# Will this change to a Trainium2 kernel pass its check?

The kernel runs 3 model parts in a row (pe, gru, lumina) on the 8 cores of one Trainium2 chip. It is written with Tile and Bass and kept as a source tree under src/, which a build step joins into one file. The check builds it, runs it in the instruction-level simulator with the race detector on, and compares the outputs with a reference. The source before the change passes.

## The change

~~~diff
--- a/src/pe/attention.py
+++ b/src/pe/attention.py
@@ -1,6 +1,5 @@
 from concourse import mybir
 from src.common import attend
-from src.common.warm import warm
 from src.pe import config as c
 AF = mybir.ActivationFunctionType
 BLOCKS = (512, 768, 1024, 0, 256)
@@ -18,10 +17,8 @@
     b, i, (at, w) = p // 6, p % 6 // 3, CHUNKS[p % 3]
     u = use(p)
     s.mx.wait(nc.tensor, u - 1)
-    if p == 0:
-        s.ht.wait(nc.tensor, 10)
-        s.qb.wait(nc.tensor, 6)
-        s.vv.wait(nc.tensor, 5)
+    s.ht.wait(nc.tensor, 10)
+    s.qb.wait(nc.tensor, 5)
     s.ro.wait(nc.tensor, 12 if b else 10)
     q = slice(128 * tile(b, i), 128 * tile(b, i) + 128)
     for h, x in enumerate(AB):
@@ -58,6 +55,8 @@
     s.ex.wait(nc.tensor, n - 1)
     if n == 0:
         s.t1.wait(nc.tensor, 6)
+        s.qb.wait(nc.tensor, 6)
+        s.vv.wait(nc.tensor, 5)
         s.fr.wait(nc.tensor, 6)
     q = slice(BLOCKS[b], BLOCKS[b] + Q)
     for kt in range(2):
@@ -103,10 +102,7 @@
         s.nd.up(attend.weigh(nc, out, cut(ps), cut(rc)))
 def programs(nc, a, t, k, s):
     n_blocks = len(BLOCKS)
-    pairs = iter(range(6 * n_blocks))
-    for _ in range(6):
-        score_pair(nc, a, t, s, next(pairs))
-        warm(nc, a, t, 3)
+    pairs = iter(range(6, 6 * n_blocks))
     turn_maxima(nc, a, t, k, s, 0)
     scores(nc, a, t, s, 0)
     for n in range(PER * n_blocks):
@@ -126,7 +122,9 @@
         if n % PER == PER - 1:
             invert(nc, a, t, s, n // PER)
     for b in range(n_blocks):
-        for p in range(6 * b, 6 * b + 6):
+        if b == 0:
+            negate(nc, t, s, 0)
+        for p in range(6 * b, 6 * b + 6) if b else ():
             max_pair(nc, a, t, s, p)
             if p % 6 == 3:
                 negate(nc, t, s, 2 * b)
--- a/src/pe/front.py
+++ b/src/pe/front.py
@@ -3,10 +3,11 @@
 from src.lumina import load as l_load
 from src.pe import attention, ln_a, load, proj, qkv
 from src.pe import config as c
-PE = """H12 T0 H3 T1 H2 B K0 T2 Q0 T3 V0 c0 c1 T4 c2 V1 c3 T5 c4 c5 K1 k0 T6 Q1 q0 T7 V2 k1 T8 q1 V3 T9 K2 Q2
-        k2 V4 q2"""
-ACT = "W T0 T1 B K0 D0 T2 Q0 D1 T3 V0 c0 c1 T4 c2 V1 c3 T5 c4 c5 K1 T6 Q1 T7 V2 T8 V3 T9 K2 Q2 V4"
-DVE = "S0 G0 S1 N0 G1 A W S2 N1 G2 S3 N2 G3 S4 N3 G4 S5 N4 G5 S6 N5 G6 S7 N6 G7 S8 N7 G8 S9 N8 G9 k0 q0 N9 k1 q1 k2 q2"
+PE = """H12 T0 H3 T1 H2 B K0 T2 Q0 T3 V0 c0 c1 T4 c2 c3 T5 c4 c5 K1 k0 T6 Q1 q0 T7 V1 k1 T8 q1 T9 K2 k2
+        P0 V2 P1 V3 P2 Q2 P3 V4 q2 P4 h2 P5 h2"""
+ACT = "W T0 T1 B K0 D0 T2 Q0 D1 T3 V0 c0 c1 T4 c2 c3 T5 c4 c5 K1 T6 Q1 T7 V1 T8 T9 K2 V2 V3 Q2 V4"
+DVE = """S0 G0 S1 N0 G1 A W S2 N1 G2 S3 N2 G3 S4 N3 G4 S5 N4 G5 S6 N5 G6 S7 N6 G7 S8 N7 G8 S9 N8 G9 k0 q0 N9 k1 q1 k2
+         M0 M1 M2 M3 q2 M4 M5"""
 UNIT = {"K": lambda g: 2 * g, "Q": lambda g: 2 * g + 1}
 def steps(order):
     for step in order.split():
@@ -28,10 +29,13 @@
                 ln_a.transpose(nc, a, t, k, s, i)
             elif op == "B":
                 ln_a.biases(nc, a, t, s, stream, tk)
-            elif op == "H":
+            elif op in "Hh":
+                s.vv.wait(nc.tensor, 5 if op == "h" else 0)
                 warm(nc, a, t, i, 6)
             elif op == "c":
                 qkv.table_block(nc, a, t, k, s, i)
+            elif op == "P":
+                attention.score_pair(nc, a, t, s, i)
             elif op == "V":
                 qkv.values(nc, a, t, s, i)
             elif op in "KQ":
@@ -60,6 +64,8 @@
                 ln_a.aggregate(nc, t, s, i)
             elif op == "N":
                 ln_a.normalize(nc, t, s, i)
+            elif op == "M":
+                attention.max_pair(nc, a, t, s, i)
             elif op == "A":
                 ln_a.gain(nc, t, s, stream, tk)
             elif op == "W":
~~~

## Review

The diff moves score_pair and max_pair of pairs 0 to 5 from attention.programs into the step lists of front.py, and shifts the waits on s.qb and s.vv. This read of src/pe/attention.py starts from the hunks: which tiles, PSUM banks and semaphores do score_pair, max_pair, negate and turn_maxima use?

~~~text
$ cat -n src/pe/attention.py | sed -n '1,80p'
1	from concourse import mybir
2	from src.common import attend
3	from src.common.warm import warm
4	from src.pe import config as c
5	AF = mybir.ActivationFunctionType
6	BLOCKS = (512, 768, 1024, 0, 256)
7	Q, PER = 256, 5
8	CHUNKS = ((0, 512), (512, 512), (1024, 256))
9	SPREAD = ((1, 0), (1, 0), (1, 1), (1, 1), (0, 0))
10	AB = ("A", "B")
11	def head(h):
12	    return slice(64 * h, 64 * h + 64)
13	def tile(b, i):
14	    return BLOCKS[b] // 128 + i
15	def use(p):
16	    return 2 * p + p // 6
17	def score_pair(nc, a, t, s, p):
18	    b, i, (at, w) = p // 6, p % 6 // 3, CHUNKS[p % 3]
19	    u = use(p)
20	    s.mx.wait(nc.tensor, u - 1)
21	    if p == 0:
22	        s.ht.wait(nc.tensor, 10)
23	        s.qb.wait(nc.tensor, 6)
24	        s.vv.wait(nc.tensor, 5)
25	    s.ro.wait(nc.tensor, 12 if b else 10)
26	    q = slice(128 * tile(b, i), 128 * tile(b, i) + 128)
27	    for h, x in enumerate(AB):
28	        last = nc.tensor.matmul(a.bank((u + h) % 3, w), lhsT=t["Q" + x][head(h), q], rhs=t["K" + x][head(h), at : at + w], start=True, stop=True)
29	    s.s.up(last)
30	def max_pair(nc, a, t, s, p):
31	    s.s.wait(nc.vector, p + 1)
32	    i = p // 3
33	    for h in range(2):
34	        s.mx.up(attend.maxima(nc, a.bank((use(p) + h) % 3, CHUNKS[p % 3][1]), t["mx"][:, i % 2, h, p % 3 : p % 3 + 1]))
35	def negate(nc, t, s, i):
36	    s.mx.wait(nc.vector, use(3 * i + 2) + 2)
37	    s.nm.up(attend.negate(nc, t["mx"][:, i % 2, :, :], t["nmx"][:, tile(i // 2, i % 2), :]))
38	def turn_maxima(nc, a, t, k, s, b):
39	    u = use(6 * b + 5) + 2
40	    s.mx.wait(nc.tensor, u - 2)
41	    s.nm.wait(nc.tensor, 2 * b + 2)
42	    for i in range(2):
43	        for h in range(2):
44	            row = slice(64 - 64 * h, 65 - 64 * h)
45	            last = nc.tensor.transpose(a.bank_bf(u % 3, 128, rows=row, at=128 * i), t["nmx"][:, tile(b, i), h : h + 1], k.ident)
46	    s.nt.up(last)
47	def store_maxima(nc, a, t, s, b):
48	    u = use(6 * b + 5) + 2
49	    s.nt.wait(nc.vector, b + 1)
50	    s.fr.wait(nc.vector, 6)
51	    for h, x in enumerate(AB):
52	        row = slice(64 - 64 * h, 65 - 64 * h)
53	        last = nc.vector.tensor_copy(t["Q" + x][row, BLOCKS[b] : BLOCKS[b] + Q], a.bank_bf(u % 3, 256, rows=row))
54	    s.mx.up(last)
55	def scores(nc, a, t, s, n):
56	    b, pair = n // PER, 4 + 2 * (n % 2)
57	    s.mx.wait(nc.tensor, use(6 * b + 5) + 3)
58	    s.ex.wait(nc.tensor, n - 1)
59	    if n == 0:
60	        s.t1.wait(nc.tensor, 6)
61	        s.fr.wait(nc.tensor, 6)
62	    q = slice(BLOCKS[b], BLOCKS[b] + Q)
63	    for kt in range(2):
64	        j = 2 * (n % PER) + kt
65	        for h, x in enumerate(AB):
66	            last = nc.tensor.matmul(a.bank(pair + h, Q, at=Q * kt), lhsT=t["K" + x][:, 128 * j : 128 * j + 128], rhs=t["Q" + x][:, q], start=True, stop=True)
67	    s.st2.up(last)
68	def exponentials(nc, a, t, s, n):
69	    s.st2.wait(nc.scalar, n + 1)
70	    s.po.wait(nc.scalar, n - 2)
71	    s.ex.up(nc.scalar.activation(t["PT"][:, n % 3, :], a.bank(4 + 2 * (n % 2), 1024), AF.Exp, scale=c.SCALE))
72	def weigh(nc, a, t, s, n):
73	    b = n // PER
74	    s.ex.wait(nc.tensor, n + 1)
75	    if n % PER == 0:
76	        s.nd.wait(nc.tensor, 2 * b)
77	    for kt in range(2):
78	        j = 2 * (n % PER) + kt
79	        for h in range(2):
80	            last = nc.tensor.matmul(a.bank(3, Q, at=Q * h), lhsT=t["V"][:, j, 64 * h : 64 * h + 128], rhs=t["PT"][:, n % 3, 512 * h + Q * kt : 512 * h + Q * kt + Q],
~~~

Score_pair writes PSUM banks (u+h)%3, reads QA, QB, KA and KB, and waits on mx, ht, qb and ro; pairs 0 to 2 read Q columns 512 to 639, pairs 3 to 5 columns 640 to 767. From the hunk lines of front.py: how does each engine run its step list, and what do h, P and M do beside the others?

~~~text
$ cat -n src/pe/front.py | sed -n '1,80p'
1	from src.common.sems import sems
2	from src.common.warm import warm
3	from src.lumina import load as l_load
4	from src.pe import attention, ln_a, load, proj, qkv
5	from src.pe import config as c
6	PE = """H12 T0 H3 T1 H2 B K0 T2 Q0 T3 V0 c0 c1 T4 c2 V1 c3 T5 c4 c5 K1 k0 T6 Q1 q0 T7 V2 k1 T8 q1 V3 T9 K2 Q2
7	        k2 V4 q2"""
8	ACT = "W T0 T1 B K0 D0 T2 Q0 D1 T3 V0 c0 c1 T4 c2 V1 c3 T5 c4 c5 K1 T6 Q1 T7 V2 T8 V3 T9 K2 Q2 V4"
9	DVE = "S0 G0 S1 N0 G1 A W S2 N1 G2 S3 N2 G3 S4 N3 G4 S5 N4 G5 S6 N5 G6 S7 N6 G7 S8 N7 G8 S9 N8 G9 k0 q0 N9 k1 q1 k2 q2"
10	UNIT = {"K": lambda g: 2 * g, "Q": lambda g: 2 * g + 1}
11	def steps(order):
12	    for step in order.split():
13	        yield step[0], int(step[1:] or 0)
14	def section(tc, a, t, k, ins, stream):
15	    nc = tc.nc
16	    s = sems(tc, "pf", "vt vec bm be ws st ag ve rs hr tr ht cd ct cs pj qb rt t1 qc ro fr pv vv s mx nm nt st2 ex po ln rc nd pp wo fin")
17	    done = {}
18	    a.used.clear()
19	    with tc.tile_critical(name="pe_front", done=done):
20	        tk = load.first(nc, t, ins, stream)
21	        nc.scalar.preload_act_table_set("natural_log_exp_and_others")
22	        tk |= load.second(nc, t, ins, stream, tk)
23	        for i in range(c.TILES):
24	            ln_a.rstd(nc, t, k, s, i)
25	        qkv.frame(nc, t, s)
26	        for op, i in steps(PE):
27	            if op == "T":
28	                ln_a.transpose(nc, a, t, k, s, i)
29	            elif op == "B":
30	                ln_a.biases(nc, a, t, s, stream, tk)
31	            elif op == "H":
32	                warm(nc, a, t, i, 6)
33	            elif op == "c":
34	                qkv.table_block(nc, a, t, k, s, i)
35	            elif op == "V":
36	                qkv.values(nc, a, t, s, i)
37	            elif op in "KQ":
38	                qkv.project(nc, a, t, s, UNIT[op](i))
39	            else:
40	                qkv.rotate(nc, a, t, k, s, UNIT[op.upper()](i))
41	        for op, i in steps(ACT):
42	            if op == "D":
43	                qkv.duplicate(nc, t, s, stream, tk, i)
44	            elif op == "W":
45	                ln_a.scale_weights(nc, t, s, stream, tk, nc.scalar, range(3))
46	            elif op == "T":
47	                ln_a.evacuate(nc, a, t, s, i)
48	            elif op == "B":
49	                ln_a.store_biases(nc, a, t, s, stream, tk)
50	            elif op == "c":
51	                qkv.store_block(nc, a, t, s, i)
52	            elif op == "V":
53	                qkv.store_values(nc, a, t, s, i)
54	            else:
55	                qkv.add_bias(nc, a, t, s, UNIT[op](i))
56	        for op, i in steps(DVE):
57	            if op == "S":
58	                ln_a.stats(nc, t, s, stream, tk, i)
59	            elif op == "G":
60	                ln_a.aggregate(nc, t, s, i)
61	            elif op == "N":
62	                ln_a.normalize(nc, t, s, i)
63	            elif op == "A":
64	                ln_a.gain(nc, t, s, stream, tk)
65	            elif op == "W":
66	                ln_a.scale_weights(nc, t, s, stream, tk, nc.vector, range(3, 8))
67	            else:
68	                qkv.combine(nc, a, t, s, UNIT[op.upper()](i))
69	        attention.programs(nc, a, t, k, s)
70	        s.vv.wait(nc.sync, 5)
71	        s.ro.wait(nc.sync, 12)
72	        tk["w_down"] = load.down(nc, t, ins, stream, 1)
73	        tk |= l_load.modulation(nc, t, ins, stream)
74	        proj.fold_scale(nc, t, s, stream, tk)
75	        for eng in (nc.vector, nc.scalar, nc.tensor, nc.gpsimd):
76	            s.fin.up(eng.drain(fusable=True))
77	        done[(s.fin.sem, 4)] = a.touched()
78	    return tk
~~~

The engines run the PE, ACT and DVE lists inside one tile_critical; h, P and M reach warm, score_pair and max_pair. Qkv.values, project, rotate and combine are called from this file. Question: which PSUM banks, tiles and counts do they use in src/pe/qkv.py?

~~~text
$ cat -n src/pe/qkv.py | sed -n '1,80p'
1	from concourse import mybir
2	from src.common import rope
3	from src.pe import config as c
4	AF = mybir.ActivationFunctionType
5	ALU = mybir.AluOpType
6	def unit(m):
7	    at, n = c.GROUPS[m // 2]
8	    return (0 if m % 2 else 1), at, n, ("QA", "QB") if m % 2 else ("KA", "KB")
9	def frame(nc, t, s):
10	    s.rs.wait(nc.gpsimd, c.TILES)
11	    jobs = [(name, slice(half, half + 64), 0.0) for name, half in (("QA", 64), ("QB", 0), ("KA", 64), ("KB", 0))]
12	    for name, rows, value in jobs + [("KA", slice(64, 65), 1.0), ("KB", slice(0, 1), 1.0)]:
13	        s.fr.wait(nc.gpsimd, s.fr.n)
14	        s.fr.up(nc.gpsimd.memset(t[name][rows, :], value))
15	def duplicate(nc, t, s, stream, tk, j):
16	    for ticket in tk["cs"][3 * j : 3 * j + 3]:
17	        stream.need(nc.scalar, ticket)
18	    for h in range(2):
19	        s.cd.up(rope.duplicate(nc, t["csrow"], t["csdup"], c.TILES, j, h))
20	def block(x):
21	    return x // 3, *((0, 4, 0), (512, 4, 4), (1024, 2, 8))[x % 3]
22	def table_block(nc, a, t, k, s, x):
23	    j, at, w, tile = block(x)
24	    s.cd.wait(nc.tensor, 2 * j + 2)
25	    s.cs.wait(nc.tensor, x - 1)
26	    for n in range(w):
27	        last = rope.transpose(nc, t["csdup"], j, tile + n, w, n, k.ident, a.bank(4 + x % 2, 128 * w))
28	    s.ct.up(last)
29	def store_block(nc, a, t, s, x):
30	    j, at, w, _ = block(x)
31	    s.ct.wait(nc.scalar, x + 1)
32	    s.cs.up(nc.scalar.copy(t[("cosT", "sinT")[j]][:, at : at + 128 * w], a.bank(4 + x % 2, 128 * w)))
33	def project(nc, a, t, s, m):
34	    col, at, n, _ = unit(m)
35	    s.ws.wait(nc.tensor, 8)
36	    s.ht.wait(nc.tensor, (at + n) // 128)
37	    s.qb.wait(nc.tensor, m - 1)
38	    ps = a.bank(2 + m % 2, n)
39	    for ch in range(c.K):
40	        last = nc.tensor.matmul(ps, lhsT=t["wqkv"][:, col, ch, :], rhs=t["hT"][:, ch, at : at + n], start=ch == 0, stop=ch == c.K - 1)
41	    s.pj.up(last)
42	def add_bias(nc, a, t, s, m):
43	    col, at, n, _ = unit(m)
44	    s.be.wait(nc.scalar, 2)
45	    s.pj.wait(nc.scalar, m + 1)
46	    s.qb.up(nc.scalar.activation(t["qk0"][:, col, at : at + n], a.bank(2 + m % 2, n), AF.Identity, bias=t["beff"][:, col : col + 1]))
47	def rotate(nc, a, t, k, s, m):
48	    col, at, n, _ = unit(m)
49	    s.qb.wait(nc.tensor, m + 1)
50	    s.cs.wait(nc.tensor, 6)
51	    s.t1.wait(nc.tensor, m - 1)
52	    s.rt.up(nc.tensor.matmul(a.bank(4 + m % 2, n), lhsT=k.rot, rhs=t["qk0"][:, col, at : at + n], start=True, stop=True))
53	def combine(nc, a, t, s, m):
54	    col, at, n, names = unit(m)
55	    cols = slice(at, at + n)
56	    q, tmp = t["qk0"][:, col, cols], t["rope_tmp"][:, m % 2, 0:n]
57	    s.cs.wait(nc.vector, 6)
58	    s.rt.wait(nc.vector, m + 1)
59	    s.t1.up(nc.vector.tensor_tensor(out=tmp, in0=a.bank(4 + m % 2, n), in1=t["sinT"][:, cols], op=ALU.mult))
60	    s.qc.up(nc.vector.tensor_tensor(out=q, in0=q, in1=t["cosT"][:, cols], op=ALU.mult))
61	    s.qc.wait(nc.vector, m + 1)
62	    for h, name in enumerate(names):
63	        rows = slice(64 * h, 64 * h + 64)
64	        s.ro.up(nc.vector.tensor_tensor(out=t[name][rows, cols], in0=q[rows], in1=tmp[rows], op=ALU.add))
65	def values(nc, a, t, s, v):
66	    s.ws.wait(nc.tensor, 8)
67	    s.ht.wait(nc.tensor, 2 * v + 2)
68	    s.be.wait(nc.tensor, 3)
69	    s.vv.wait(nc.tensor, v - 1)
70	    for i in range(2):
71	        ps = a.bank(6 + v % 2, 128, at=128 * i)
72	        for ch in range(c.K):
73	            nc.tensor.matmul(ps, lhsT=t["hT"][:, ch, 128 * (2 * v + i) : 128 * (2 * v + i) + 128], rhs=t["wqkv"][:, 2, ch, :], start=ch == 0, stop=False)
74	        last = nc.tensor.matmul(ps, lhsT=t["ones"][0:1, :], rhs=t["bvrow"][:, :], start=False, stop=True)
75	    s.pv.up(last)
76	def store_values(nc, a, t, s, v):
77	    s.pv.wait(nc.scalar, v + 1)
78	    out = t["V"][:, 2 * v : 2 * v + 2, :].rearrange("p n (x d) -> p n x d", x=3)[:, :, 0::2, :]
79	    s.vv.up(nc.scalar.copy(out, a.bank(6 + v % 2, 256).rearrange("p (n x d) -> p n x d", n=2, x=2)))
~~~

Those lines put project m in bank 2+m%2, rotate m in 4+m%2 and values v in 6+v%2, so K2 meets the score banks in bank 2 and the h step's bank argument 6 meets V4's bank 6. Next, the name warm from both hunks: which tile does it read, which bank does it write, and does it signal anything?

~~~text
$ cat -n src/common/warm.py | sed -n '1,20p'
1	def warm(nc, a, t, n, bank=7, times=4):
2	    ones = t["ones"][:, :].unsqueeze(1).broadcast_to([128, times, 128])
3	    for _ in range(n):
4	        last = nc.tensor.matmul(a.bank(bank, 128 * times).rearrange("p (n c) -> p n c", n=times), lhsT=t["ones"][:, :], rhs=ones, start=True, stop=True)
5	    return last
~~~

From the import of sems in src/pe/front.py line 1: how do wait and up count, what does a wait on 0 or a negative number do, and is a repeated wait emitted again?

~~~text
$ cat -n src/common/sems.py | sed -n '1,60p'
1	class Sem:
2	    def __init__(self, tc, name):
3	        self.sem = tc.alloc_semaphore(name)
4	        self.n = 0
5	        self.seen = {}
6	    def up(self, inst, by=1):
7	        inst.then_inc(self.sem, by)
8	        self.n += by
9	        return self.n
10	    def wait(self, engine, value):
11	        key = str(engine.engine)
12	        if value > self.seen.get(key, 0):
13	            engine.wait_ge(self.sem, value)
14	            self.seen[key] = value
15	def sems(tc, prefix, names):
16	    space = type("Sems", (), {})()
17	    for name in names.split():
18	        setattr(space, name, Sem(tc, f"{prefix}_{name}"))
19	    return space
~~~

Warm reads the ones tile and writes 512 columns of its bank, 7 by default and 6 for H and h; it signals nothing. Sem.wait drops values not above the last one seen by that engine, so 0 emits nothing. From max_pair's tile mx: where are mx, nmx, qk0, rope_tmp and hT placed, and could mx share bytes?

~~~text
$ grep -rnE '"(mx|nmx|rope_tmp|qk0|hT|ones|PT|QA|KA|bvrow)"|def bank|def touched|overlay|alias' src
src/pe/plan.py:4:    "hT": ("A", 20480, (128, 8, 1280), BF),
src/pe/plan.py:10:    "qk0": ("A", 57344, (128, 2, 1280), BF),
src/pe/plan.py:24:    "mx": ("D", 3776, (128, 2, 2, 3), F32),
src/pe/plan.py:28:    "QA": ("D", 9216, (128, 1280), BF),
src/pe/plan.py:30:    "KA": ("D", 28160, (128, 1280), BF),
src/pe/plan.py:33:    "bvrow": ("D", 18176, (1, 128), BF),
src/pe/plan.py:35:    "rope_tmp": ("D", 32768, (128, 2, 512), BF),
src/pe/plan.py:36:    "PT": ("D", 19456, (128, 3, 1024), BF),
src/pe/plan.py:37:    "nmx": ("D", 25600, (128, 10, 2), BF),
src/pe/plan.py:50:    "ones": ("D", 64000, (128, 128), BF),
src/pe/ln_a.py:20:    s.bm.up(pe.matmul(row, lhsT=t["ones"][0:1, 0:1], rhs=t["bvraw"][:, :], start=False, stop=True))
src/pe/ln_a.py:27:    s.be.up(nc.scalar.copy(t["bvrow"][:, :], a.bank(7, 128, rows=slice(0, 1), at=64)))
src/pe/ln_a.py:63:    s.ht.up(nc.scalar.copy(t["hT"][:, :, 128 * i : 128 * i + 128], ps))
src/pe/attention.py:34:        s.mx.up(attend.maxima(nc, a.bank((use(p) + h) % 3, CHUNKS[p % 3][1]), t["mx"][:, i % 2, h, p % 3 : p % 3 + 1]))
src/pe/attention.py:37:    s.nm.up(attend.negate(nc, t["mx"][:, i % 2, :, :], t["nmx"][:, tile(i // 2, i % 2), :]))
src/pe/attention.py:45:            last = nc.tensor.transpose(a.bank_bf(u % 3, 128, rows=row, at=128 * i), t["nmx"][:, tile(b, i), h : h + 1], k.ident)
src/pe/attention.py:71:    s.ex.up(nc.scalar.activation(t["PT"][:, n % 3, :], a.bank(4 + 2 * (n % 2), 1024), AF.Exp, scale=c.SCALE))
src/pe/attention.py:80:            last = nc.tensor.matmul(a.bank(3, Q, at=Q * h), lhsT=t["V"][:, j, 64 * h : 64 * h + 128], rhs=t["PT"][:, n % 3, 512 * h + Q * kt : 512 * h + Q * kt + Q],
src/pe/qkv.py:8:    return (0 if m % 2 else 1), at, n, ("QA", "QB") if m % 2 else ("KA", "KB")
src/pe/qkv.py:11:    jobs = [(name, slice(half, half + 64), 0.0) for name, half in (("QA", 64), ("QB", 0), ("KA", 64), ("KB", 0))]
src/pe/qkv.py:12:    for name, rows, value in jobs + [("KA", slice(64, 65), 1.0), ("KB", slice(0, 1), 1.0)]:
src/pe/qkv.py:40:        last = nc.tensor.matmul(ps, lhsT=t["wqkv"][:, col, ch, :], rhs=t["hT"][:, ch, at : at + n], start=ch == 0, stop=ch == c.K - 1)
src/pe/qkv.py:46:    s.qb.up(nc.scalar.activation(t["qk0"][:, col, at : at + n], a.bank(2 + m % 2, n), AF.Identity, bias=t["beff"][:, col : col + 1]))
src/pe/qkv.py:52:    s.rt.up(nc.tensor.matmul(a.bank(4 + m % 2, n), lhsT=k.rot, rhs=t["qk0"][:, col, at : at + n], start=True, stop=True))
src/pe/qkv.py:56:    q, tmp = t["qk0"][:, col, cols], t["rope_tmp"][:, m % 2, 0:n]
src/pe/qkv.py:73:            nc.tensor.matmul(ps, lhsT=t["hT"][:, ch, 128 * (2 * v + i) : 128 * (2 * v + i) + 128], rhs=t["wqkv"][:, 2, ch, :], start=ch == 0, stop=False)
src/pe/qkv.py:74:        last = nc.tensor.matmul(ps, lhsT=t["ones"][0:1, :], rhs=t["bvrow"][:, :], start=False, stop=True)
src/gru/recur.py:14:        nc.tensor.matmul(rz, lhsT=t["ones"][0:1, 0:32], rhs=b_rz, start=True, stop=False)
src/gru/recur.py:15:        nc.tensor.matmul(nx, lhsT=t["ones"][0:1, 0:32], rhs=b_n, start=True, stop=False)
src/schedule.py:28:    nc.vector.memset(t["ones"][:, :], 1.0)
src/common/warm.py:2:    ones = t["ones"][:, :].unsqueeze(1).broadcast_to([128, times, 128])
src/common/warm.py:4:        last = nc.tensor.matmul(a.bank(bank, 128 * times).rearrange("p (n c) -> p n c", n=times), lhsT=t["ones"][:, :], rhs=ones, start=True, stop=True)
src/common/arena.py:34:    def bank(self, i, cols=BANK, rows=slice(0, 128), at=0):
src/common/arena.py:39:    def bank_bf(self, i, cols=2 * BANK, rows=slice(0, 128), at=0):
src/common/arena.py:47:    def touched(self, *but):
src/lumina/attention.py:20:            scores(nc, a.bank(3, 256, at=256 * u), keys, u, q, t["ones"][p : p + 1, :], t["lnmT"][p : p + 1, slot, :])
~~~

The grep placed mx at D 3776, nmx at D 25600, and showed bvrow stored from bank 7 and read by values. The early max_pair writes decide a possible overlap. From its hit in src/pe/plan.py: which other tiles of D cover 3776 to 3824 or 25600 to 25640?

~~~text
$ cat -n src/pe/plan.py | sed -n '1,60p'
1	from src.common.arena import BF, F32
2	PLAN = {
3	    "x": ("A", 0, (128, 10, 1024), BF),
4	    "hT": ("A", 20480, (128, 8, 1280), BF),
5	    "wraw": ("A", 40960, (128, 3, 8, 128), BF),
6	    "wqkv": ("A", 47104, (128, 3, 8, 128), BF),
7	    "hrow0": ("A", 53248, (128, 1024), BF),
8	    "hrow1": ("A", 55296, (128, 1024), BF),
9	    "hrow2": ("D", 30720, (128, 1024), BF),
10	    "qk0": ("A", 57344, (128, 2, 1280), BF),
11	    "csrow": ("A", 62464, (128, 2, 10, 32), BF),
12	    "w_down": ("A", 0, (128, 32, 1024), BF),
13	    "w_up": ("B", 0, (128, 8, 4096), BF),
14	    "w_o": ("C", 0, (128, 8, 1024), BF),
15	    "csdup": ("D", 19456, (128, 2, 10, 128), BF),
16	    "vec": ("D", 3136, (128, 48), F32),
17	    "gain": ("D", 3328, (128, 8), F32),
18	    "bqk": ("D", 3872, (128, 2), BF),
19	    "gb_a": ("D", 3424, (128, 2, 8), BF),
20	    "mv": ("D", 3456, (128, 16, 2), F32),
21	    "rs": ("D", 3584, (128, 16), F32),
22	    "beff": ("D", 3648, (128, 4), F32),
23	    "raw": ("D", 3680, (128, 2, 12), F32),
24	    "mx": ("D", 3776, (128, 2, 2, 3), F32),
25	    "tiny": ("D", 3840, (128, 4), F32),
26	    "cosT": ("D", 4096, (128, 1280), BF),
27	    "sinT": ("D", 6656, (128, 1280), BF),
28	    "QA": ("D", 9216, (128, 1280), BF),
29	    "QB": ("D", 11776, (128, 1280), BF),
30	    "KA": ("D", 28160, (128, 1280), BF),
31	    "KB": ("D", 61440, (128, 1280), BF),
32	    "V": ("D", 14336, (128, 10, 192), BF),
33	    "bvrow": ("D", 18176, (1, 128), BF),
34	    "bvraw": ("D", 18432, (1, 128), BF),
35	    "rope_tmp": ("D", 32768, (128, 2, 512), BF),
36	    "PT": ("D", 19456, (128, 3, 1024), BF),
37	    "nmx": ("D", 25600, (128, 10, 2), BF),
38	    "rc": ("D", 30720, (128, 2, 256), F32),
39	    "send_g": ("D", 34816, (128, 8, 96), BF),
40	    "send_e": ("D", 36352, (128, 8, 64), BF),
41	    "recv_g": ("D", 37376, (128, 8, 96), BF),
42	    "recv_e": ("D", 38912, (128, 8, 64), BF),
43	    "xo_g": ("D", 39936, (96, 1024), BF),
44	    "xo_e": ("D", 41984, (128, 512), BF),
45	    "bc_g": ("D", 43008, (128, 4, 1024), BF),
46	    "bc_e": ("D", 51200, (128, 4, 512), BF),
47	    "xb_g": ("D", 55296, (96, 1024), F32),
48	    "xb_e": ("D", 59392, (128, 512), F32),
49	    "h2T": ("D", 61440, (128, 8, 160), BF),
50	    "ones": ("D", 64000, (128, 128), BF),
51	    "vrow": ("D", 64256, (48, 128), BF),
52	    "hid": ("D", 4096, (128, 32, 160), BF),
53	    "bb_g": ("D", 19456, (96, 1024), F32),
54	    "bb_e": ("D", 23552, (128, 512), F32),
55	    "h2_g": ("D", 25600, (96, 1024), BF),
56	    "h2_e": ("D", 27648, (128, 512), BF),
57	    "y_g": ("D", 28672, (96, 1024), BF),
58	    "y_e": ("D", 30720, (128, 512), BF),
59	}
~~~

By the plan, raw ends at 3776 (3680 plus 2*12*4), mx ends at 3824 before tiny at 3840, and PT ends at 25600 (19456 plus 3*1024*2) where nmx starts. From the programs hunk: in src/pe/attention.py, where do negate, turn_maxima, scores and weigh stand on each engine?

~~~text
$ cat -n src/pe/attention.py | sed -n '80,145p'
80	            last = nc.tensor.matmul(a.bank(3, Q, at=Q * h), lhsT=t["V"][:, j, 64 * h : 64 * h + 128], rhs=t["PT"][:, n % 3, 512 * h + Q * kt : 512 * h + Q * kt + Q],
81	                                    start=j == 0 and h == 0, stop=j == c.TILES - 1, skip_group_check=True)
82	    s.po.up(last)
83	def invert(nc, a, t, s, b):
84	    s.po.wait(nc.scalar, PER * b + PER)
85	    s.nd.wait(nc.scalar, 2 * b - 2)
86	    rc = t["rc"][:, b % 2, :]
87	    for h in range(2):
88	        s.ln.up(attend.log_sums(nc, a.bank(3, Q, rows=head(1 - h), at=Q * h), rc[head(h)]))
89	    s.ln.wait(nc.scalar, 2 * b + 2)
90	    s.rc.up(attend.inverse(nc, rc))
91	def divide(nc, a, t, s, b):
92	    s.rc.wait(nc.vector, b + 1)
93	    at = BLOCKS[b]
94	    for h in range(2):
95	        ps, rc = a.bank(3, Q, rows=head(h), at=Q * h), t["rc"][head(h), b % 2, :]
96	        if at < c.FIRST:
97	            out = t["send_e"][head(h), at // 64 : at // 64 + 4, :]
98	            cut = lambda x: x.rearrange("p (r i) -> p r i", r=4)
99	        else:
100	            step = (at - c.FIRST) // 128
101	            out = t["send_g"][head(h), :, :].rearrange("p r (t i) -> p t r i", t=6)[:, step : step + 2, :, :]
102	            cut = lambda x: x.rearrange("p (t r i) -> p t r i", t=2, r=8)
103	        s.nd.up(attend.weigh(nc, out, cut(ps), cut(rc)))
104	def programs(nc, a, t, k, s):
105	    n_blocks = len(BLOCKS)
106	    pairs = iter(range(6 * n_blocks))
107	    for _ in range(6):
108	        score_pair(nc, a, t, s, next(pairs))
109	        warm(nc, a, t, 3)
110	    turn_maxima(nc, a, t, k, s, 0)
111	    scores(nc, a, t, s, 0)
112	    for n in range(PER * n_blocks):
113	        b, (before, behind) = n // PER, SPREAD[n % PER]
114	        if (n + 1) % PER:
115	            scores(nc, a, t, s, n + 1)
116	        if b + 1 < n_blocks and before:
117	            score_pair(nc, a, t, s, next(pairs))
118	        weigh(nc, a, t, s, n)
119	        if b + 1 < n_blocks and behind:
120	            score_pair(nc, a, t, s, next(pairs))
121	        if n % PER == PER - 1 and b + 1 < n_blocks:
122	            turn_maxima(nc, a, t, k, s, b + 1)
123	            scores(nc, a, t, s, n + 1)
124	    for n in range(PER * n_blocks):
125	        exponentials(nc, a, t, s, n)
126	        if n % PER == PER - 1:
127	            invert(nc, a, t, s, n // PER)
128	    for b in range(n_blocks):
129	        for p in range(6 * b, 6 * b + 6):
130	            max_pair(nc, a, t, s, p)
131	            if p % 6 == 3:
132	                negate(nc, t, s, 2 * b)
133	        negate(nc, t, s, 2 * b + 1)
134	        store_maxima(nc, a, t, s, b)
135	        if b:
136	            divide(nc, a, t, s, b - 1)
137	    divide(nc, a, t, s, n_blocks - 1)
~~~

Those lines keep bank order: scores(0) stands on PE before weigh(0), so its new qb 6 and vv 5 waits come before bank 3 and V are used; negate(0) and negate(1) follow M5. From ln_a.transpose and evacuate, found in front.py: which banks do T and B use, and which count frees them?

~~~text
$ cat -n src/pe/ln_a.py | sed -n '8,68p'
8	    s.vec.up(nc.vector.tensor_copy(t["gain"][:, :], t["gb_a"][:, 0, :]))
9	def biases(nc, a, t, s, stream, tk):
10	    pe = nc.tensor
11	    for ticket in [tk["gb"][1]] + tk["w"] + [tk["bv"]]:
12	        stream.need(pe, ticket)
13	    b_a = t["gb_a"][:, 1, :]
14	    for m in range(2):
15	        for ch in range(c.K):
16	            pe.matmul(a.bank(7, 1, at=m), lhsT=t["wraw"][:, m, ch, :], rhs=b_a[:, ch : ch + 1], start=ch == 0, stop=ch == c.K - 1)
17	    row = a.bank(7, 128, rows=slice(0, 1), at=64)
18	    for ch in range(c.K):
19	        pe.matmul(row, lhsT=b_a[:, ch : ch + 1], rhs=t["wraw"][:, 2, ch, :], start=ch == 0, stop=False)
20	    s.bm.up(pe.matmul(row, lhsT=t["ones"][0:1, 0:1], rhs=t["bvraw"][:, :], start=False, stop=True))
21	def store_biases(nc, a, t, s, stream, tk):
22	    for ticket in tk["bqk"]:
23	        stream.need(nc.scalar, ticket)
24	    s.bm.wait(nc.scalar, 1)
25	    for m in range(2):
26	        s.be.up(nc.scalar.activation(t["beff"][:, m : m + 1], a.bank(7, 1, at=m), AF.Identity, bias=t["bqk"][:, m : m + 1]))
27	    s.be.up(nc.scalar.copy(t["bvrow"][:, :], a.bank(7, 128, rows=slice(0, 1), at=64)))
28	def scale_weights(nc, t, s, stream, tk, eng, chunks):
29	    s.vec.wait(eng, 1)
30	    for ticket in tk["w"]:
31	        stream.need(eng, ticket)
32	    for ch in chunks:
33	        out, w, g = t["wqkv"][:, :, ch, :], t["wraw"][:, :, ch, :], t["gain"][:, ch : ch + 1]
34	        if eng is nc.scalar:
35	            s.ws.up(eng.activation(out, w, AF.Copy, scale=g))
36	        else:
37	            s.ws.up(eng.tensor_scalar(out, w, g, None, ALU.mult))
38	def stats(nc, t, s, stream, tk, i):
39	    stream.need(nc.vector, tk["x", i])
40	    raw = t["raw"][:, i % 2, :]
41	    for j in range(2):
42	        s.st.up(nc.vector.bn_stats(out=raw[:, 6 * j : 6 * j + 6], in_=t["x"][:, i, 512 * j : 512 * j + 512]))
43	def aggregate(nc, t, s, i):
44	    s.st.wait(nc.vector, 2 * i + 2)
45	    s.ag.up(nc.vector.bn_aggr(out=t["mv"][:, i, :], in_=t["raw"][:, i % 2, :]))
46	def rstd(nc, t, k, s, i):
47	    s.ag.wait(nc.gpsimd, i + 1)
48	    s.rs.up(norm.rstd(nc, t["mv"][:, i, 1:2], t["rs"][:, i : i + 1], k.mhalf[:, 0:1], c.EPS, s.ve))
49	def normalize(nc, t, s, i):
50	    s.rs.wait(nc.vector, i + 1)
51	    s.tr.wait(nc.vector, i - 2)
52	    s.hr.up(norm.normalize(nc, t[f"hrow{i % 3}"][:, :], t["x"][:, i, :], t["mv"][:, i, 0:1], t["rs"][:, i : i + 1]))
53	def transpose(nc, a, t, k, s, i):
54	    s.hr.wait(nc.tensor, i + 1)
55	    s.ht.wait(nc.tensor, i - 1)
56	    ps, h = a.bank_bf(i % 2), t[f"hrow{i % 3}"]
57	    for ch in range(c.K):
58	        last = nc.tensor.transpose(ps[:, 128 * ch : 128 * ch + 128], h[:, ch :: c.K], k.ident)
59	    s.tr.up(last)
60	def evacuate(nc, a, t, s, i):
61	    s.tr.wait(nc.scalar, i + 1)
62	    ps = a.bank_bf(i % 2).rearrange("p (c r) -> p c r", c=c.K)
63	    s.ht.up(nc.scalar.copy(t["hT"][:, :, 128 * i : 128 * i + 128], ps))
~~~

T uses banks 0 and 1 and ht 10 follows their ten copies; B uses bank 7, which values guards with be 3. GROUPS is still unread, yet unit() needs it. From the diff's s.vv, s.qb, s.ro and ht waits: does Q1 hold columns 512 to 767, and where else in src are vv, qb, ro, mx and pv signalled or awaited?

~~~text
$ grep -rnE 'GROUPS *=|TILES *=|FIRST *=|s\.(vv|qb|ro|mx|pv|s|nm)\.|warm\(' src
src/pe/proj.py:8:    s.ro.wait(nc.gpsimd, 12)
src/pe/config.py:2:TILES = ROWS // 128
src/pe/config.py:6:FIRST = 512
src/pe/config.py:9:GROUPS = ((0, 256), (256, 512), (768, 512))
src/pe/front.py:32:                warm(nc, a, t, i, 6)
src/pe/front.py:70:        s.vv.wait(nc.sync, 5)
src/pe/front.py:71:        s.ro.wait(nc.sync, 12)
src/pe/attention.py:20:    s.mx.wait(nc.tensor, u - 1)
src/pe/attention.py:23:        s.qb.wait(nc.tensor, 6)
src/pe/attention.py:24:        s.vv.wait(nc.tensor, 5)
src/pe/attention.py:25:    s.ro.wait(nc.tensor, 12 if b else 10)
src/pe/attention.py:29:    s.s.up(last)
src/pe/attention.py:31:    s.s.wait(nc.vector, p + 1)
src/pe/attention.py:34:        s.mx.up(attend.maxima(nc, a.bank((use(p) + h) % 3, CHUNKS[p % 3][1]), t["mx"][:, i % 2, h, p % 3 : p % 3 + 1]))
src/pe/attention.py:36:    s.mx.wait(nc.vector, use(3 * i + 2) + 2)
src/pe/attention.py:37:    s.nm.up(attend.negate(nc, t["mx"][:, i % 2, :, :], t["nmx"][:, tile(i // 2, i % 2), :]))
src/pe/attention.py:40:    s.mx.wait(nc.tensor, u - 2)
src/pe/attention.py:41:    s.nm.wait(nc.tensor, 2 * b + 2)
src/pe/attention.py:54:    s.mx.up(last)
src/pe/attention.py:57:    s.mx.wait(nc.tensor, use(6 * b + 5) + 3)
src/pe/attention.py:109:        warm(nc, a, t, 3)
src/pe/qkv.py:37:    s.qb.wait(nc.tensor, m - 1)
src/pe/qkv.py:46:    s.qb.up(nc.scalar.activation(t["qk0"][:, col, at : at + n], a.bank(2 + m % 2, n), AF.Identity, bias=t["beff"][:, col : col + 1]))
src/pe/qkv.py:49:    s.qb.wait(nc.tensor, m + 1)
src/pe/qkv.py:64:        s.ro.up(nc.vector.tensor_tensor(out=t[name][rows, cols], in0=q[rows], in1=tmp[rows], op=ALU.add))
src/pe/qkv.py:69:    s.vv.wait(nc.tensor, v - 1)
src/pe/qkv.py:75:    s.pv.up(last)
src/pe/qkv.py:77:    s.pv.wait(nc.scalar, v + 1)
src/pe/qkv.py:79:    s.vv.up(nc.scalar.copy(out, a.bank(6 + v % 2, 256).rearrange("p (n x d) -> p n x d", n=2, x=2)))
src/common/warm.py:1:def warm(nc, a, t, n, bank=7, times=4):
~~~

Yes: GROUPS puts Q1 at 256 to 767, so pairs 0 to 5 read columns 512 to 767 finished by ro 8, and K2 ends at 1280 with ro 10; the grep listed the direct uses of the seven semaphore names in its pattern. From a.bank and a.used, printed above: where do banks lie in src/common/arena.py, and does first use of a bank or tile add a wait?

~~~text
$ cat -n src/common/arena.py | sed -n '1,60p'
1	from concourse import mybir
2	BF = mybir.dt.bfloat16
3	F32 = mybir.dt.float32
4	SIZE = {BF: 2, F32: 4}
5	REGIONS = {"A": (0, 65536), "B": (65536, 65536), "C": (131072, 16384), "D": (147456, 65344)}
6	TOTAL = 212800
7	BANK = 512
8	class Tensors(dict):
9	    def __init__(self, used):
10	        super().__init__()
11	        self.used = used
12	    def __getitem__(self, name):
13	        self.used.add(name)
14	        return super().__getitem__(name)
15	class Arena:
16	    def __init__(self, nc):
17	        self.nc = nc
18	        base = -(-nc.sbuf_base // 32) * 32
19	        self.slab = nc.alloc_sbuf_tensor("arena_slab", [128, TOTAL], mybir.dt.uint8)
20	        self.base = base
21	        self.pairs = [nc.alloc_psum_tensor(f"banks{2 * i}{2 * i + 1}", [128, 2 * BANK], F32) for i in range(4)]
22	        self.used = set()
23	        self.t = Tensors(self.used)
24	    def place(self, plan):
25	        for name, (region, offset, shape, dtype) in plan.items():
26	            start, room = REGIONS[region]
27	            size = SIZE[dtype]
28	            for n in shape[1:]:
29	                size *= n
30	            assert offset % 32 == 0 and offset + size <= room, (name, offset, size, room)
31	            assert name not in self.t, name
32	            self.t[name] = self.nc.alloc_sbuf_tensor_at(name, list(shape), dtype, offset=self.base + start + offset)
33	        return self.t
34	    def bank(self, i, cols=BANK, rows=slice(0, 128), at=0):
35	        start = BANK * (i % 2) + at
36	        assert start + cols <= 2 * BANK
37	        self.used.add(i // 2)
38	        return self.pairs[i // 2][rows, start : start + cols]
39	    def bank_bf(self, i, cols=2 * BANK, rows=slice(0, 128), at=0):
40	        return self.bank(i, cols // 2, rows, at // 2).bitcast(BF)
41	    def whole(self, *names):
42	        out = []
43	        for n in names:
44	            x = self.pairs[n] if isinstance(n, int) else dict.__getitem__(self.t, n)
45	            out.append(x[tuple(slice(None) for _ in x.shape)])
46	        return out
47	    def touched(self, *but):
48	        names = [n for n in self.used if n not in but]
49	        return self.whole(*sorted(names, key=str))
~~~

Arena fixes bank i in pair i//2 with 512 columns each, so banks 0 to 7 are disjoint, and bank() adds no wait. From attend.maxima and attend.negate, called in max_pair and negate: does src/common/attend.py touch any tile, engine or semaphore beyond the passed operands, which the moved M steps would now interleave with combine of q2?

~~~text
$ grep -rnE . src/common/attend.py
1:from concourse import mybir
2:AF = mybir.ActivationFunctionType
3:ALU = mybir.AluOpType
4:AX = mybir.AxisListType
5:def maxima(nc, ps, out):
6:    return nc.vector.tensor_reduce(out=out, in_=ps, axis=AX.X, op=ALU.max)
7:def negate(nc, partial, out):
8:    with nc.allow_low_precision("a maximum rounded to bfloat16 is subtracted from every key alike"):
9:        return nc.vector.tensor_reduce(out=out, in_=partial, axis=AX.X, op=ALU.max, negate=True)
10:def log_sums(nc, ps, out):
11:    return nc.scalar.activation(out, ps, AF.Ln)
12:def inverse(nc, logs):
13:    return nc.scalar.activation(logs, logs, AF.Exp, scale=-1.0)
14:def weigh(nc, out, ps, rc):
15:    return nc.vector.tensor_tensor(out=out, in0=ps, in1=rc, op=ALU.mult)
~~~

The grep showed that maxima, negate and weigh are single vector instructions on the passed operands and touch no semaphore. K2/bank 2, V4/bank 6, Q2/bank 3, t1/banks 4 and 5 and the mx bytes are closed by printed lines. Does the check on the changed kernel confirm that nothing blocks or races?

## Verdict

1. The change interleaves pairs 0 to 5 with V2, V3, Q2, V4, q2; h warms bank 6, and qb 6 and vv 5 move to scores(0).
2. Operands: Q1 covers columns 256 to 767 (config.py:9), block 0 reads 512 to 767; ro 10 is five combines of two increments, k0 to k2. Other blocks keep ro 12.
3. Banks: T's 0 and 1 are freed by ht 10, K2's bank 2 by qb 5; mx u-1 guards reuse in the rotation. Q2's bank 3 awaits qb 4 before writing and qb 6 before weigh. q2's bank 5 awaits t1 4; scores(0) awaits t1 6.
4. Bank 6, the heaviest risk: V2 awaits vv 1, V4 vv 3. h awaits vv 5, after store_values of V4, before warm overwrites it; scores(1) stands later on PE.
5. Blocking: P1 to P3 need M0 to M2, which follow k2 on DVE. ACT runs K2 V2 V3 Q2 V4 as PE issues them. q2 needs qb 6 and t1 4; its combine follows M3, whose P3 precedes q2. P4 needs M3, P5 needs M4. No cycle.
6. Memory: mx lies at 3776 to 3824 and nmx from 25600, clear of raw, tiny, csdup and PT.
7. Counts: qb and vv rise on scalar, ro and mx on vector, each in program order. Negate(0) and negate(1) await mx 6 and 12; 24 pairs remain for the later blocks.

Forecast: passes.

## The check

~~~text
tile_stack_pe_gru_lumina.py: 40 modules, 1528 lines
Relative error of output 0 in the simulator: 3.135e-03
Relative error of output 1 in the simulator: 4.352e-03
Relative error of output 2 in the simulator: 4.836e-03
1 passed
~~~

## What the pass rests on

The check passed, with output errors of 3.135e-03, 4.352e-03 and 4.836e-03, and no block or race was reported. The wait that step 4 weighed most is the new vv 5 before the h steps. Without it, does the check report an unordered access to bank 6?

The wait on vv 5 ahead of each h step guards PSUM bank 6: values(4) fills it and store_values(4) reads it on the scalar engine before raising vv to 5. Between V4 and the first h, the tensor engine meets new waits on qb 6, t1 4 and mx 7; qb 6 comes from Q2, ahead of V4 on ACT, t1 4 from the combine of q1, and mx 7 from M3. None of them follows V4's copy. Without the wait, warm's matmul may overwrite bank 6 unordered with that read, likely raising the race detector's RaceCondition.

~~~diff
--- a/src/pe/front.py
+++ b/src/pe/front.py
@@ -30,7 +30,6 @@
             elif op == "B":
                 ln_a.biases(nc, a, t, s, stream, tk)
             elif op in "Hh":
-                s.vv.wait(nc.tensor, 5 if op == "h" else 0)
                 warm(nc, a, t, i, 6)
             elif op == "c":
                 qkv.table_block(nc, a, t, k, s, i)
~~~

Likely a data race: the race detector should raise RaceCondition between warm's matmul write on the tensor engine (warm.py line 4) and the scalar copy of V4 from bank 6 (qkv.py line 79).

~~~text
tile_stack_pe_gru_lumina.py: 40 modules, 1527 lines
E   concourse.bass_interp.WorkerRaceCondition: Worker process crashed during simulation: 1 (exit code 1), 2 (exit code 1), 3 (exit code 1), 4 (exit code 1), 5 (exit code 1), 6 (exit code 1), 7 (exit code 1), 8 (exit code 1)
E   Worker 1 raised bass_rust.PsumBankConflict: PSUM bank conflict (core 0): PE WRITE(banks67) and the earlier Activation READ(banks67) both use PSUM bank 6, partitions 0-31, and nothing orders them: the earlier instruction is Activation instruction #43 and engine PE is only synchronized with Activation instructions through #42. Two engines may not access one 2048-byte PSUM bank within the same 32-partition quadrant at the same time, reads included and whether or not their bytes overlap (here partitions 0-127 on Activation and 0-127 on PE): the bank is one single-ported RAM per partition and the hardware does not arbitrate. On trn2 the NEFF runs to completion and NRT reports TRAINIUM_NC_ERROR_TYPE_PSUM_COLLISION (NRT_EXEC_COMPLETED_WITH_ERR, code 1004), a colliding read can return corrupted data and a colliding Activation or DVE write is mostly dropped; measured for every pairing of a PE write, an Activation read or write and a DVE read or write in one block, clean across quadrants and across banks. Order the two with a semaphore wait, or put them on different banks. (neuron-cc's sch
E   Prior Instruction I-738 : ACT TensorCopy wait:S[pf_pv]>=5 out=[dt.bfloat16@timed_kernel/V_137_set+1536:[[1920, 128], [192, 2], [128, 2], [1, 64]]] in=[dt.float32@banks67_set:[[1024, 128], [1, 256]]]  update:S[pf_vv]++1 layer=timed_kernel
E   Current Instruction I-654 :  PE Matmult out=[dt.float32@banks67_set:[[1024, 128], [1, 512]]] in=[dt.bfloat16@timed_kernel/ones_155_set:[[128, 128], [0, 4], [1, 128]], dt.bfloat16@timed_kernel/ones_155_set:[[128, 128], [1, 128]]] start_tensor_calc=True stop_tensor_calc=True tile_size=(128, 128) tile_position=(0, 0)  layer=timed_kernel
E   Prior READ AP: PhysicalAccessPattern(ap=[[1024, 128], [1, 256]], offset=0, dtype=dt.float32, dynamic_ap_info=None, memref='banks67', memsetref='banks67_set', shape_register=None, bass_ap=None)
E   Current WRITE AP: PhysicalAccessPattern(ap=[[1024, 128], [1, 512]], offset=0, dtype=dt.float32, dynamic_ap_info=None, memref='banks67', memsetref='banks67_set', shape_register=None, bass_ap=None)
E   Prior Instruction Traceback:
E     File "test_sim_stack_pe_gru_lumina.py", line 1161, in test_tile_stack_pe_gru_lumina
E       _rtest()
E     File "test_sim_stack_pe_gru_lumina.py", line 867, in test_tile_stack_pe_gru_lumina
E       _ret = tile_stack_pe_gru_lumina_kernel(tc, ins, outs)
E     File "src/main.py:8, in tile_stack_pe_gru_lumina_kernel
E       schedule__run(tc, ins, outs)
E     File "src/schedule.py:32, in schedule__run
E       tk = pe_front__section(tc, a, t, k, ins, stream)
E     File "src/pe/front.py:56, in pe_front__section
E       pe_qkv__store_values(nc, a, t, s, i)
E     File "src/pe/qkv.py:79, in pe_qkv__store_values
E       s.vv.up(nc.scalar.copy(out, a.bank(6 + v % 2, 256).rearrange("p (n x d) -> p n x d", n=2, x=2)))
E   Current Instruction Traceback:
E     File "test_sim_stack_pe_gru_lumina.py", line 1161, in test_tile_stack_pe_gru_lumina
E       _rtest()
E     File "test_sim_stack_pe_gru_lumina.py", line 867, in test_tile_stack_pe_gru_lumina
E       _ret = tile_stack_pe_gru_lumina_kernel(tc, ins, outs)
E     File "src/main.py:8, in tile_stack_pe_gru_lumina_kernel
E       schedule__run(tc, ins, outs)
E     File "src/schedule.py:32, in schedule__run
E       tk = pe_front__section(tc, a, t, k, ins, stream)
E     File "src/pe/front.py:33, in pe_front__section
E       common_warm__warm(nc, a, t, i, 6)
E     File "src/common/warm.py:4, in common_warm__warm
E       last = nc.tensor.matmul(a.bank(bank, 128 * times).rearrange("p (n c) -> p n c", n=times), lhsT=t["ones"][:, :], rhs=ones, start=True, stop=True)
E   (The other workers' errors are in this exception's `raised`, and on stderr.)
1 failed
~~~

## Why

In src/pe/front.py the changed kernel puts a tensor-engine wait for vv 5 ahead of the h steps. store_values (src/pe/qkv.py line 79) raises vv on the scalar engine with its copy of V4 from PSUM bank 6, which warm's matmuls then overwrite. The changed kernel passed with that wait. With it deleted, the check failed: worker 1 raised PsumBankConflict on bank 6, naming that copy and warm's matmul as ordered by nothing. The runs do not isolate the interleaved score and maximum pairs or the moved qb wait.

In these runs, warm's matmuls after the V steps held where the tensor engine had first waited for vv 5, the count raised by the last store_values copy, and failed where that wait was removed.

Read before the verdict: src/pe/attention.py:1-80, src/pe/front.py:1-80, src/pe/qkv.py:1-80, src/common/warm.py:1-20, src/common/sems.py:1-60, src/pe/plan.py:1-60, src/pe/attention.py:80-145, src/pe/ln_a.py:8-68, src/common/arena.py:1-60.
